# Will this change to a Trainium2 kernel pass its check?

The kernel runs 3 model parts in a row (bertl, mixerl, mpt1b) on the 8 cores of one Trainium2 chip. It is written with Tile and Bass and kept as a source tree under src/, which a build step joins into one file. The check builds it, runs it in the instruction-level simulator with the race detector on, and compares the outputs with a reference. The source before the change passes.

## The change

~~~diff
--- a/src/bertl/attention.py
+++ b/src/bertl/attention.py
@@ -1,55 +1,48 @@
+from itertools import chain
 from src.bertl import inproj, probs, scores
 from src.common.order import run, weave
 from src.common.section import Section
-def _uses(k, s, names, pairs):
-    names = names + [n for n in sorted(k.used, key=str) if isinstance(n, str)]
-    pairs = sorted({*pairs, *(n for n in k.used if not isinstance(n, str))})
-    k.used.clear()
-    for line in (s.pe, s.act, s.dve, s.pool):
-        if line.n:
-            s.ends(line.last(), *(k.a[n] for n in names), *(k.a.pairs[i] for i in pairs))
-def columns_early(k):
+def columns(k):
     nc, a, s = k.nc, k.a, k.s
     out = a.bank(7)[:, :22]
     s.dve.wait(s.pe.mark(nc.tensor.matmul(out, lhsT=a["vecs0"][:], rhs=a["ident"][:22, :22], start=True, stop=True)))
     k.free[7] = s.dve.mark(nc.vector.tensor_copy(out=a["cols0"][:], in_=out))
     s.act.wait(k.free[7])
-QK = ["q0", "q1", "kk", "k0", "k1"]
-def head0(k):
-    with Section(k, "head0") as s:
-        for j in range(3):
-            inproj.flip_tile(k, j)
-        columns_early(k)
-        run(inproj.queries_keys(k, 0, 0))
-        for j in range(3, 5):
-            inproj.flip_tile(k, j)
-        run(inproj.queries_keys(k, 0, 320))
-        _uses(k, s, [f"x{j}" for j in range(5)] + ["xT0", "ident", "wq", "wk", "cols0", "vecs0", "q0", "kk"], range(4))
-def head1(k):
-    with Section(k, "head1") as s:
-        scores.split(k, 0)
-        other = scores.both(k, 0, ((0, 4), (4, 1)))
-        for j in range(5, 8):
-            inproj.flip_tile(k, j, dve=False)
-            run(other, 2)
-        weave(inproj.queries_keys(k, 1, 0), other, 2)
-        for j in range(8, 10):
-            inproj.flip_tile(k, j, dve=False)
-            run(other, 2)
-        weave(inproj.queries_keys(k, 1, 320), other, 2)
-        scores.split(k, 1)
-        run(other)
-        other = scores.both(k, 1, ((0, 1), (1, 4)))
-        for b in range(2):
-            weave(inproj.values(k, b), other, 2)
-        run(other)
-        names = [f"x{j}" for j in range(5, 10)] + ["xT0", "xT1", "ident", "wq", "wk", "wv", "cols0", "v", "bv", "nm", "part"]
-        _uses(k, s, names + QK, range(4))
-def mix(k, chunk):
-    if k.mixing is None:
-        k.mixing = probs.pipeline(k)
-    with Section(k, f"mix{chunk}") as s:
-        while next(k.mixing) < chunk:
+def project(k):
+    flips = lambda tiles, dve: chain(*(inproj.flip_tile(k, j, dve) for j in tiles))
+    run(flips(range(3), True))
+    columns(k)
+    run(inproj.queries_keys(k, 0, 0, dve=True))
+    run(flips((3, 4), True))
+    run(inproj.queries_keys(k, 0, 320, dve=True))
+    other = scores.both(k, 0, ((0, 4), (4, 1)))
+    weave(flips((5, 6, 7), False), other)
+    weave(inproj.queries_keys(k, 1, 0), other)
+    weave(flips((8, 9), False), other)
+    run(other)
+    scores.rows(k)
+    last = inproj.queries_keys(k, 1, 320)
+    run(last, 3)
+    scores.rows(k)
+    run(last)
+    other = scores.both(k, 1, ((0, 1), (1, 4)))
+    weave(inproj.values(k, 0), other)
+    scores.rows(k)
+    weave(inproj.values(k, 1), other, 2)
+    run(other)
+    scores.rows(k)
+def attention(k):
+    a = k.a
+    with Section(k, "attention") as s:
+        project(k)
+        steps = probs.pipeline(k)
+        while next(steps) < 2:
             pass
-        _uses(k, s, [], [])
+        s.ends(s.dve.last(), a["mixA"])
+        run(steps)
+        names = [f"x{j}" for j in range(10)] + [f"p{i}" for i in range(4)]
+        names += ["xT0", "xT1", "ident", "wq", "wk", "wv", "vecs0", "cols0", "q0", "q1", "k0", "k1", "v", "bv", "nm", "part", "ls", "rec"]
+        for line in (s.pe, s.act, s.dve):
+            s.ends(line.last(), *(a[n] for n in names), *a.pairs)
+        s.ends(s.dve.last(), a["mixB"])
 
--- a/src/bertl/inproj.py
+++ b/src/bertl/inproj.py
@@ -21,21 +21,35 @@
             s.act.wait(full)
             k.free[i] = s.act.mark(nc.scalar.copy(out=dst, in_=src))
         k.xt_ready[j].append(k.free[i])
+        yield
 def turn(k):
     k.turns += 1
     return 4 + k.turns % 2
-def queries_keys(k, b, c0):
+def queries_keys(k, b, c0, dve=False):
     nc, a, s = k.nc, k.a, k.s
-    for w, bias, out in (("wq", "b_q", "q0"), ("wk", "b_k", "kk")):
+    cols = slice(b * 640 + c0, b * 640 + c0 + 320)
+    for w, bias, out in (("wq", "b_q", "q"), ("wk", "b_k", "k")):
         i = turn(k)
         bank = a.bank(i)[:, :320]
         s.pe.wait(k.free[i], *(m for j in range(5 if c0 else 3) for m in k.xt_ready[5 * b + j]))
         for n in range(8):
             mm = nc.tensor.matmul(bank, lhsT=a[w][:, n, :], rhs=a[f"xT{b}"][:, n, c0 : c0 + 320], start=n == 0, stop=n == 7)
-        s.act.wait(s.pe.mark(mm))
-        col = a["cols0"][:, COL[bias] : COL[bias] + 1]
-        k.free[i] = s.act.mark(nc.scalar.activation(out=a[out][:, b * 640 + c0 : b * 640 + c0 + 320], in_=bank, func=ACT.Identity, bias=col))
-        k.qk_ready[b] = k.free[i]
+            if n in (2, 5):
+                yield
+        full = s.pe.mark(mm)
+        for h in range(2):
+            hp = slice(64 * h, 64 * h + 64)
+            col = a["cols0"][hp, COL[bias] : COL[bias] + 1]
+            line = s.dve if h and dve else s.act
+            line.wait(full)
+            if h and dve:
+                inst = nc.vector.tensor_scalar(out=a[out + "1"][hp, cols], in0=bank[hp], scalar1=col, scalar2=None, op0=ALU.add)
+            else:
+                inst = nc.scalar.activation(out=a[f"{out}{h}"][hp, cols], in_=bank[hp], func=ACT.Identity, bias=col)
+            k.qk_ready[b, h] = line.mark(inst)
+        if dve:
+            s.pe.wait(k.qk_ready[b, 0])
+        k.free[i] = k.qk_ready[b, 1]
         yield
 def values(k, b):
     nc, a, s = k.nc, k.a, k.s
--- a/src/bertl/plan.py
+++ b/src/bertl/plan.py
@@ -26,9 +26,8 @@
     "wv": (154112, (128, 8, 128), BF, 0, 0),
     "q0": (156160, (128, 1280), BF, 0, 1),
     "q1": (158720, (128, 1280), BF, 0, 1),
-    "kk": (161280, (128, 1280), BF, 0, 1),
-    "k0": (163840, (128, 1280), BF, 0, 1),
-    "k1": (166400, (128, 1280), BF, 0, 1),
+    "k0": (161280, (128, 1280), BF, 0, 1),
+    "k1": (163840, (128, 1280), BF, 0, 1),
     "v": (168960, (128, 10, 256), BF, 0, 1),
     "nm": (174080, (128, 10, 128), BF, 0, 1),
     "mixA": (176640, (128, 8, 96), BF, 0, 1),
--- a/src/bertl/probs.py
+++ b/src/bertl/probs.py
@@ -15,7 +15,6 @@
     s.act.wait(s.pe.mark(mm), k.p_free[slot])
     e = s.act.mark(nc.scalar.activation(out=a[f"p{slot}"][:, :, :w], in_=a.pairs[i][:, :, :w], func=ACT.Exp, scale=0.125))
     k.free[2 * i] = k.free[2 * i + 1] = e
-    k.used |= {f"p{slot}", i, "q0", "q1", "k0", "k1"}
     return e, slot
 def add(k, c, r, e, slot):
     nc, a, s = k.nc, k.a, k.s
@@ -26,17 +25,21 @@
         lhsT = a["v"][:, 5 * b + r, 128 * h : 128 * h + 128]
         mm = nc.tensor.matmul(a.bank(bank + h)[:, :w], lhsT=lhsT, rhs=a[f"p{slot}"][:, h, :w], start=r == 0, stop=r == 4)
     k.p_free[slot] = k.summed = s.pe.mark(mm)
-    k.used |= {f"p{slot}", bank // 2, "v"}
 def divide(k, c):
     nc, a, s = k.nc, k.a, k.s
     _, _, n, group, m0, _ = CHUNKS[c]
     w, bank = n * 128, 4 + 2 * (c % 2)
-    b0, b1, ls, rec = a.bank(bank)[:, :w], a.bank(bank + 1)[:, :w], a["ls"][:64, :w], a["rec"][:, :w]
+    b0, b1, ls, rec = a.bank(bank)[:, :w], a.bank(bank + 1)[:, :w], a["ls"][:, :w], a["rec"][:, :w]
     s.act.wait(k.summed, k.rec_free)
-    s.act.wait(s.act.mark(nc.scalar.activation(out=ls, in_=b0[64:128], func=ACT.Ln)))
-    e = s.act.mark(nc.scalar.activation(out=rec[0:64], in_=ls, func=ACT.Exp, scale=-1.0))
+    m = s.act.mark(nc.scalar.activation(out=ls[0:64], in_=b0[64:128], func=ACT.Ln))
     s.dve.wait(k.summed, k.rec_free)
-    m = s.dve.mark(nc.vector.reciprocal(out=rec[64:128], in_=b1[0:64]))
+    if c < 2:
+        s.act.wait(m)
+        e = s.act.mark(nc.scalar.activation(out=rec[0:64], in_=ls[0:64], func=ACT.Exp, scale=-1.0))
+        m = s.dve.mark(nc.vector.reciprocal(out=rec[64:128], in_=b1[0:64]))
+    else:
+        s.act.wait(s.act.mark(nc.scalar.activation(out=ls[64:128], in_=b1[0:64], func=ACT.Ln)))
+        m = e = s.act.mark(nc.scalar.activation(out=rec, in_=ls, func=ACT.Exp, scale=-1.0))
     view = "p (j s q) -> p j s q"
     out = a["mix" + group][:].rearrange("p s (j q) -> p j s q", q=16)[:, m0 : m0 + n]
     for h, src, wait in ((1, b1, m), (0, b0, e)):
@@ -44,7 +47,6 @@
         s.dve.wait(wait)
         i0, i1 = (x[hp].rearrange(view, s=8, q=16) for x in (src, rec))
         k.free[bank + h] = k.rec_free = s.dve.mark(nc.vector.tensor_tensor(out=out[hp], in0=i0, in1=i1, op=ALU.mult))
-    k.used |= {bank // 2, "ls", "rec", "mix" + group}
 def pipeline(k):
     steps = [(c, r) for c in range(len(CHUNKS)) for r in range(5)]
     made, due, done = [], {}, -1
--- a/src/bertl/scores.py
+++ b/src/bertl/scores.py
@@ -1,22 +1,17 @@
+from src.bertl.inproj import turn
 from src.common.ctx import ALU, AX
-def split(k, b):
-    a, g, s = k.a, k.nc.gpsimd, k.s
-    c = slice(b * 640, (b + 1) * 640)
-    s.pool.wait(k.qk_ready[b])
-    for out, src in ((a["k0"][0:64, c], a["kk"][0:64, c]), (a["k1"][64:128, c], a["kk"][64:128, c]), (a["q1"][:, c], a["q0"][:, c])):
-        k.split_ready[b] = s.pool.mark(g.tensor_copy(out=out, in_=src))
-        s.pool.wait(k.split_ready[b])
 def maxima(k, b, i0, n):
-    nc, a = k.nc, k.a
+    nc, a, s = k.nc, k.a, k.s
     tiles = slice(5 * b + i0, 5 * b + i0 + n)
     keys = b * 640
     for i in range(n + 1):
         for h in range(2):
-            s, hp, bank = k.s, slice(64 * h, 64 * h + 64), a.bank(6 + h)
-            s.pe.wait(k.free[6 + h], k.qk_ready[b])
+            bank = a.bank(6 + h)
+            s.pe.wait(k.free[6 + h], k.qk_ready[b, h])
             for t in range(n) if i == n else (i,):
-                lhsT = a["q0"][hp, (5 * b + i0 + t) * 128 : (5 * b + i0 + t + 1) * 128]
-                out, rhs = (bank, a["kk"][hp, keys : keys + 512]) if i < n else (bank[:, t * 128 : (t + 1) * 128], a["kk"][hp, keys + 512 : keys + 640])
+                lhsT = a[f"q{h}"][:, (5 * b + i0 + t) * 128 : (5 * b + i0 + t + 1) * 128]
+                kh = a[f"k{h}"]
+                out, rhs = (bank, kh[:, keys : keys + 512]) if i < n else (bank[:, t * 128 : (t + 1) * 128], kh[:, keys + 512 : keys + 640])
                 mm = nc.tensor.matmul(out, lhsT=lhsT, rhs=rhs, start=True, stop=True)
             s.dve.wait(s.pe.mark(mm))
             if i < n:
@@ -25,19 +20,21 @@
                 out, src = a["part"][:, tiles, 1 - h, 1], bank[:, : n * 128].rearrange("p (t r) -> p t r", t=n)
             k.free[6 + h] = s.dve.mark(nc.vector.tensor_reduce(out=out, in_=src, axis=AX.X, op=ALU.max))
             yield
-    s = k.s
     s.dve.wait(k.free[6], k.free[7])
     dst = a["nm"][:, tiles, :].rearrange("p t (h z) -> p t h z", h=2)[:, :, :, 0]
     neg = s.dve.mark(nc.vector.tensor_reduce(out=dst, in_=a["part"][:, tiles], axis=AX.X, op=ALU.max, negate=True))
-    s.pe.wait(neg)
+    k.rows_due.append((b, i0, n, neg))
+def rows(k):
+    nc, a, s = k.nc, k.a, k.s
+    b, i0, n, neg = k.rows_due.pop(0)
+    i = turn(k)
+    s.pe.wait(k.free[i], neg)
     for t in range(n):
-        mm = nc.tensor.matmul(a.bank(6)[:, t * 128 : (t + 1) * 128], lhsT=a["nm"][:, 5 * b + i0 + t, :], rhs=a["ident"][:], start=True, stop=True)
-    s.act.wait(s.pe.mark(mm), k.split_ready[b])
+        mm = nc.tensor.matmul(a.bank(i)[:, t * 128 : (t + 1) * 128], lhsT=a["nm"][:, 5 * b + i0 + t, :], rhs=a["ident"][:], start=True, stop=True)
+    s.act.wait(s.pe.mark(mm))
     cols = slice((5 * b + i0) * 128, (5 * b + i0 + n) * 128)
-    nc.scalar.copy(out=a["q0"][64:65, cols], in_=a.bank(6)[64:65, : n * 128])
-    k.free[6] = s.act.mark(nc.scalar.copy(out=a["q1"][0:1, cols], in_=a.bank(6)[0:1, : n * 128]))
-    k.row_ready[b] = k.free[6]
-    yield
+    nc.scalar.copy(out=a["q0"][64:65, cols], in_=a.bank(i)[64:65, : n * 128])
+    k.free[i] = k.row_ready[b] = s.act.mark(nc.scalar.copy(out=a["q1"][0:1, cols], in_=a.bank(i)[0:1, : n * 128]))
 def both(k, b, parts):
     for i0, n in parts:
         yield from maxima(k, b, i0, n)
--- a/src/common/consts.py
+++ b/src/common/consts.py
@@ -8,8 +8,11 @@
         i = s.pool.mark(nc.gpsimd.affine_select(
             out=a["ident"][:], in_=a["ident"][:], compare_op=ALU.not_equal, fill=1.0, base=0, pattern=[[-1, 128]], channel_multiplier=1,
         ))
-        k0, k1 = a["k0"], a["k1"]
-        for ap, value in ((a["nm"][:], 0.0), (a["v"][:], 1.0), (k0[64:128], 0.0), (k1[0:64], 0.0), (k0[64:65], 1.0), (k1[0:1], 1.0)):
+        q0, q1, k0, k1 = (a[n] for n in ("q0", "q1", "k0", "k1"))
+        for ap, value in (
+            (q0[64:128], 0.0), (q1[0:64], 0.0), (k0[64:128], 0.0), (k1[0:64], 0.0), (k0[64:65], 1.0), (k1[0:1], 1.0),
+            (a["nm"][:], 0.0), (a["v"][:], 1.0),
+        ):
             zeros = s.pool.mark(nc.gpsimd.memset(ap, value))
             s.pool.wait(zeros)
         nc.vector.memset(a["ones"][:], 1.0)
@@ -23,7 +26,7 @@
             for j in range(tiles):
                 m = s.dve.mark(nc.vector.tensor_copy(out=a[name][:, j, 16 * j : 16 * j + 16], in_=a["s16"][:]))
         s.ends(m, *(a[n] for n in ("ident", "ones", "s16", "selA", "selB")))
-        s.ends(zeros, *(a[n] for n in ("nm", "v", "k0", "k1")))
+        s.ends(zeros, q0, q1, k0, k1, a["nm"], a["v"])
 def columns(k, vecs, cols, bank):
     nc, a = k.nc, k.a
     at = a[vecs].shape[0]
--- a/src/common/ctx.py
+++ b/src/common/ctx.py
@@ -12,7 +12,6 @@
         self.free = [None] * 8
         self.turns = self.pair_turn = self.p_turn = self.unit = 0
         self.p_free = [None] * 4
-        self.used = set()
-        self.xt_ready, self.qk_ready, self.v_ready, self.split_ready, self.row_ready = {}, {}, {}, {}, {}
-        self.mixing = self.summed = self.rec_free = None
+        self.xt_ready, self.qk_ready, self.v_ready, self.row_ready, self.rows_due = {}, {}, {}, {}, []
+        self.summed = self.rec_free = None
 
--- a/src/schedule.py
+++ b/src/schedule.py
@@ -1,4 +1,5 @@
-from src.bertl import attention, rows
+from src.bertl import rows
+from src.bertl.attention import attention
 from src.bertl import config as bertl
 from src.bertl import loads as bertl_loads
 from src.bertl import plan as bertl_plan
@@ -51,13 +52,10 @@
 def first_link(k):
     a = k.a
     with Link(k, "attention", 4, [a[n][:] for n in ("recvA", "recvB", "allxA0", "allxA1")]) as link:
-        attention.head0(k)
-        attention.head1(k)
         rows.residual(k)
         rows.biases(k)
-        attention.mix(k, 2)
+        attention(k)
         link.scatter(a["recvA"][:], a["mixA"][:], "R p S t -> S p R t")
-        attention.mix(k, 3)
         k.nc.scalar.preload_act_table_set("gelu_apprx_tanh_and_others")
         link.scatter(a["recvB"][:], a["mixB"][:], "R p S t -> S p R t")
         rows.out_proj(k, "A")
~~~

## Review

The diff merges the sections head0, head1 and mix into one Section named attention, and drops the k.used bookkeeping. Which lines of src/ define Section or call its ends, and which lines use names the change removes, such as kk, split_ready, used, mixing, head0 and columns_early?

~~~text
$ grep -rnE 'class Section|Section\(|\bkk\b|split_ready|k\.used|self\.used|mixing|head0|head1|columns_early|\.ends\(' src
src/mpt1b/rows.py:9:    with Section(k, "mpt_norm") as s:
src/mpt1b/rows.py:13:        s.ends(m, x, ln, a["pn"])
src/mpt1b/rows.py:16:    with Section(k, "mpt_flip") as s:
src/mpt1b/rows.py:28:            s.ends(e, a["pnT"], a.pairs[2])
src/mpt1b/rows.py:29:        s.ends(full, a["pn"], a["ident"])
src/mpt1b/rows.py:32:    with Section(k, "mpt_gains") as s:
src/mpt1b/rows.py:40:        s.ends(s.act.last(), a["phT"], a["palln"], a["cols1"])
src/mpt1b/rows.py:41:        s.ends(s.dve.last(), a["phT"], a["palln"], a["cols1"])
src/mpt1b/rows.py:45:    with Section(k, f"finish_p{i}") as s:
src/mpt1b/rows.py:53:        s.ends(full, a["ident"], a["y1"], a["s16"], a[f"prp{i}"])
src/mpt1b/rows.py:54:        s.ends(e, a[f"y2_{i}"], a.pairs[2 + i % 4 // 2])
src/bertl/inproj.py:29:    for w, bias, out in (("wq", "b_q", "q0"), ("wk", "b_k", "kk")):
src/bertl/probs.py:18:    k.used |= {f"p{slot}", i, "q0", "q1", "k0", "k1"}
src/bertl/probs.py:29:    k.used |= {f"p{slot}", bank // 2, "v"}
src/bertl/probs.py:47:    k.used |= {bank // 2, "ls", "rec", "mix" + group}
src/bertl/rows.py:9:    with Section(k, "residual") as s:
src/bertl/rows.py:13:        s.ends(m, a["xbA"], a["xbB"], a["xoA"], a["xoB"], a["r_bo"])
src/bertl/rows.py:16:    with Section(k, "biases") as s:
src/bertl/rows.py:18:        s.ends(m, a["r_bab"], a["r_ba"], a["r_bd"])
src/bertl/rows.py:23:    with Section(k, "out_proj" + g) as s:
src/bertl/rows.py:37:        s.ends(full, a["recv" + g], a["wo"])
src/bertl/rows.py:38:        s.ends(m, a.pairs[pair], a["xb" + g], a[sn], a[f"ln{i}"], a["nrm" + g])
src/bertl/rows.py:44:    with Section(k, "flip" + g) as s:
src/bertl/rows.py:47:            s.ends(m, x1T, a.pairs[pair], a["cols0"])
src/bertl/rows.py:48:        s.ends(s.pe.last(), a["nrm" + g], a["ident"])
src/bertl/rows.py:55:    with Section(k, "keep" + g) as s:
src/bertl/rows.py:62:            s.ends(m, a["hi"], a["lo"])
src/bertl/rows.py:63:        s.ends(m, a[sn], a[tn], a[f"ln{i}"], a["r_ga"], a["r_bab"])
src/bertl/rows.py:70:    with Section(k, "add_up" + g) as s:
src/bertl/rows.py:77:        s.ends(m, a.pairs[pair], *(a[src] for _, src in parts))
src/bertl/rows.py:79:            s.ends(m, a["sel" + g])
src/bertl/rows.py:81:            s.ends(m, a["ident"])
src/bertl/rows.py:88:    with Section(k, "second_norm" + g) as s:
src/bertl/rows.py:100:        s.ends(m, a.pairs[pair], ln, a[tn], y0, a["r_gm"], a["r_bm"], *([a[sn]] if g == "B" else []))
src/bertl/plan.py:29:    "kk": (161280, (128, 1280), BF, 0, 1),
src/bertl/attention.py:5:    names = names + [n for n in sorted(k.used, key=str) if isinstance(n, str)]
src/bertl/attention.py:6:    pairs = sorted({*pairs, *(n for n in k.used if not isinstance(n, str))})
src/bertl/attention.py:7:    k.used.clear()
src/bertl/attention.py:10:            s.ends(line.last(), *(k.a[n] for n in names), *(k.a.pairs[i] for i in pairs))
src/bertl/attention.py:11:def columns_early(k):
(93 lines in all)
~~~

That list was cut at 40 of 93 lines: it showed rows.py sections ending their tiles, old k.used writers in probs.py, but not the class Section. The attention.py import names src.common.section. What does section.py hold: how do the class, its ends, mark, wait and last work?

~~~text
$ grep -rnE . src/common/section.py
1:class Line:
2:    def __init__(self, section, eng, sem):
3:        self.section, self.eng, self.sem, self.n, self.seen = section, eng, sem, 0, {}
4:    def mark(self, inst):
5:        inst.then_inc(self.sem, 1)
6:        self.n += 1
7:        return self, self.n
8:    def wait(self, *marks):
9:        for m in marks:
10:            if m is not None and m[0].section is self.section and self.seen.get(m[0], 0) < m[1]:
11:                self.eng.wait_ge(m[0].sem, m[1])
12:                self.seen[m[0]] = m[1]
13:    def last(self):
14:        return (self, self.n) if self.n else None
15:class Sems:
16:    def __init__(self, tc):
17:        names = ("pe", "act", "dve", "pool")
18:        self.sets = [{n: tc.alloc_semaphore(f"{n}_{i}") for n in names} for i in range(3)]
19:        self.turn = 0
20:    def take(self):
21:        self.turn += 1
22:        return self.sets[self.turn % len(self.sets)]
23:class Section:
24:    def __init__(self, k, name):
25:        self.k, self.name = k, name
26:    def __enter__(self):
27:        nc, sems = self.k.nc, self.k.sems.take()
28:        self.pe = Line(self, nc.tensor, sems["pe"])
29:        self.act = Line(self, nc.scalar, sems["act"])
30:        self.dve = Line(self, nc.vector, sems["dve"])
31:        self.pool = Line(self, nc.gpsimd, sems["pool"])
32:        self.done = {}
33:        self.k.s = self
34:        self.guard = self.k.tc.tile_critical(name=self.name, done=self.done)
35:        self.guard.__enter__()
36:        return self
37:    def ends(self, mark, *tensors):
38:        if mark[0].section is self:
39:            self.done.setdefault((mark[0].sem, mark[1]), []).extend(t[:] for t in tensors)
40:    def __exit__(self, *exc):
(45 lines in all)
~~~

The first list placed the tile kk in src/bertl/plan.py line 29, and the diff moves k0 and k1 there to 161280 and 163840. Which tiles lie near these bytes, with which sizes, and how long do they live?

~~~text
$ cat -n src/bertl/plan.py | sed -n '1,80p'
1	from src.common.ctx import BF, F32
2	PLAN = {
3	    "part": (4384, (128, 10, 2, 2), F32, 0, 1),
4	    "bv": (4544, (128, 128), BF, 0, 0),
5	    "wo": (34816, (128, 8, 1024), BF, 0, 1),
6	    "hi": (34816, (96, 1024), BF, 2, 3),
7	    "lo": (36864, (96, 1024), BF, 2, 3),
8	    "hidB": (38912, (128, 4, 4, 128), BF, 3, 4),
9	    "wu": (51200, (128, 8, 512), BF, 0, 3),
10	    "wd": (59392, (128, 4, 1024), BF, 0, 4),
11	    "recvA": (86016, (128, 8, 96), BF, 0, 1),
12	    "recvB": (87552, (128, 8, 64), BF, 0, 1),
13	    "y0B": (86016, (64, 1024), BF, 4, 4),
14	    "allxA0": (88576, (128, 8, 8, 48), BF, 0, 2),
15	    "allxA1": (94720, (128, 8, 8, 48), BF, 0, 2),
16	    "allxB": (100864, (128, 8, 8, 64), BF, 1, 3),
17	    "xT0": (129536, (128, 8, 640), BF, 0, 0),
18	    "xT1": (139776, (128, 8, 640), BF, 0, 0),
19	    "s": (133632, (128, 1024), F32, 1, 2),
20	    "t": (137728, (128, 1024), F32, 1, 4),
21	    "s2": (141824, (128, 1024), F32, 1, 4),
22	    "x1TA": (145920, (128, 2, 8, 48), BF, 1, 1),
23	    "t2": (145920, (128, 1024), F32, 2, 4),
24	    "wq": (150016, (128, 8, 128), BF, 0, 0),
25	    "wk": (152064, (128, 8, 128), BF, 0, 0),
26	    "wv": (154112, (128, 8, 128), BF, 0, 0),
27	    "q0": (156160, (128, 1280), BF, 0, 1),
28	    "q1": (158720, (128, 1280), BF, 0, 1),
29	    "kk": (161280, (128, 1280), BF, 0, 1),
30	    "k0": (163840, (128, 1280), BF, 0, 1),
31	    "k1": (166400, (128, 1280), BF, 0, 1),
32	    "v": (168960, (128, 10, 256), BF, 0, 1),
33	    "nm": (174080, (128, 10, 128), BF, 0, 1),
34	    "mixA": (176640, (128, 8, 96), BF, 0, 1),
35	    "mixB": (178176, (128, 8, 64), BF, 0, 1),
36	    "xbA": (183808, (96, 1024), F32, 0, 1),
37	    "xbB": (187904, (64, 1024), F32, 0, 1),
38	    "xoA": (192000, (96, 1024), BF, 0, 0),
39	    "xoB": (194048, (64, 1024), BF, 0, 0),
40	    "nrmB": (192000, (64, 1024), BF, 1, 2),
41	    "nrmA": (196096, (96, 1024), BF, 1, 1),
42	    "r_bab": (198144, (96, 1024), F32, 0, 2),
43	    "x1TB": (202240, (128, 8, 64), BF, 2, 2),
44	    "hidA0": (203264, (128, 4, 3, 128), BF, 2, 2),
45	    "hidA1": (206336, (128, 4, 3, 128), BF, 2, 2),
46	    "y0A": (209408, (96, 1024), BF, 2, 4),
47	}
48	for _i, _n in enumerate(("bo", "ga", "ba", "gm", "bm", "bd")):
49	    PLAN["r_" + _n] = (67584 + 2048 * _i, (96, 1024), BF, 0, 4 if _n in ("gm", "bm") else 2)
50	for _i in range(4):
51	    PLAN[f"p{_i}"] = (109056 + 2048 * _i, (128, 2, 512), BF, 1, 1)
52	PLAN["ls"] = (117248, (128, 512), F32, 1, 1)
53	PLAN["rec"] = (119296, (128, 512), F32, 1, 1)
54	for _j in range(10):
55	    PLAN[f"x{_j}"] = (109056 + 2048 * _j, (128, 1024), BF, 0, 0)
56	for _j in range(6):
57	    PLAN[f"part{_j}"] = (109056 + 2048 * _j, (128, 1024), BF, 2, 3)
58	    PLAN[f"rp{_j}"] = (121344 + 2048 * _j, (128, 1024), BF, 1, 3)
59	for _j in range(4):
60	    PLAN[f"part{6 + _j}"] = (43008 + 2048 * _j, (128, 1024), BF, 3, 4)
61	    PLAN[f"rp{6 + _j}"] = (100864 + 2048 * _j, (128, 1024), BF, 4, 4)
~~~

section.py lines 8 to 12 drop a wait whose mark belongs to another section, and lines 37 to 39 collect ends into done. plan.py places p0 to p3, ls and rec at 109056 to 119296, over x0 to x5, yet one section now uses both. What does the exit of the section do with semaphores and done?

~~~text
$ cat -n src/common/section.py | sed -n '36,45p'
36	        return self
37	    def ends(self, mark, *tensors):
38	        if mark[0].section is self:
39	            self.done.setdefault((mark[0].sem, mark[1]), []).extend(t[:] for t in tensors)
40	    def __exit__(self, *exc):
41	        if exc[0] is None:
42	            for line in (self.pe, self.act, self.dve, self.pool):
43	                if line.n:
44	                    self.done.setdefault((line.sem, line.n), [])
45	        return self.guard.__exit__(*exc)
~~~

The plan lines shown carry an offset, a shape, a type and two stage numbers, with x tiles ending at stage 0 and p tiles starting at stage 1. Which code of src/common reads PLAN, and where are tiles allocated and looked up?

~~~text
$ grep -rnE 'PLAN|class |stage|def __getitem__|release|\.pairs|\.bank =|def bank|tile_pool|\.tile\(' src/common
src/common/flip.py:6:        bank = a.pairs[pair][:, half, : 4 * rows]
src/common/warm.py:6:        out = a.pairs[pair][:, 0, :].rearrange("p (a b) -> p a b", a=4)
src/common/warm.py:9:        s.ends(s.pe.mark(mm), a["ones"], a.pairs[pair])
src/common/section.py:1:class Line:
src/common/section.py:15:class Sems:
src/common/section.py:23:class Section:
src/common/ctx.py:8:class Ctx:
src/common/arena.py:26:class Arena:
src/common/arena.py:30:        self.pairs = [nc.alloc_psum_tensor(f"pair{i}", [128, 2, 512], F32) for i in range(4)]
src/common/arena.py:31:    def __getitem__(self, name):
src/common/arena.py:36:    def bank(self, i):
src/common/arena.py:37:        return self.pairs[i // 2][:, i % 2, :]
src/common/stream.py:2:class Stream:
src/common/mlp.py:12:        bank = a.pairs[i][:, 0, :n]
src/common/mlp.py:21:        s.ends(e, a.pairs[i], hid, *([cols] if cols is not None else []))
src/common/mlp.py:28:            bank = a.pairs[i][:, n, :]
src/common/mlp.py:36:            s.ends(e, a.pairs[i], part)
src/common/consts.py:35:        s.ends(m, a[vecs], a[cols], a["ident"], a.pairs[bank // 2])
src/common/plan.py:2:PLAN = {
src/common/plan.py:14:    PLAN[f"ln{_i}"] = (3616 + 96 * _i, (128, 24), F32, 0, 5)
src/common/exchange.py:2:class Link:
~~~

Section exit adds each used line's last count to done with an empty list, unless ends has already put it there; no clear of semaphores was shown. The grep pointed to the class Arena in src/common/arena.py from line 26. Does Arena place tiles by raw offset?

~~~text
$ cat -n src/common/arena.py | sed -n '1,40p'
1	from src.common.ctx import BF, F32
2	BASE = 16512
3	SIZE = 212800
4	BYTES = {BF: 2, F32: 4}
5	def plan_of(layers):
6	    plan = {}
7	    for rows in layers:
8	        for name, row in rows.items():
9	            assert name not in plan, name
10	            plan[name] = row
11	    return plan
12	def check(plan):
13	    spans = []
14	    for name, (off, shape, dt, first, last) in plan.items():
15	        size = BYTES[dt]
16	        for n in shape[1:]:
17	            size *= n
18	        assert off % 32 == 0 and off + size <= SIZE, (name, off, size)
19	        spans.append((off, off + size, first, last, name))
20	    spans.sort()
21	    for i, (lo, hi, first, last, name) in enumerate(spans):
22	        for lo2, hi2, first2, last2, name2 in spans[i + 1 :]:
23	            if lo2 >= hi:
24	                break
25	            assert last < first2 or last2 < first, f"{name} [{lo}, {hi}) and {name2} [{lo2}, {hi2}) share bytes in one phase"
26	class Arena:
27	    def __init__(self, nc, plan):
28	        check(plan)
29	        self.nc, self.plan, self.placed = nc, plan, {}
30	        self.pairs = [nc.alloc_psum_tensor(f"pair{i}", [128, 2, 512], F32) for i in range(4)]
31	    def __getitem__(self, name):
32	        if name not in self.placed:
33	            off, shape, dt, _, _ = self.plan[name]
34	            self.placed[name] = self.nc.alloc_sbuf_tensor_at(name, list(shape), dt, offset=BASE + off)
35	        return self.placed[name]
36	    def bank(self, i):
37	        return self.pairs[i // 2][:, i % 2, :]
~~~

Section.__enter__ calls tile_critical with done. Hazards named now: x and p bytes shared inside one section, cross-section waits dropped, semaphore reuse, and q or k halves before memset. Where do lib/concourse files define tile_critical?

~~~text
$ grep -rnE tile_critical lib/concourse
(library or docs, not printed)
~~~

arena.py places tiles at raw offsets, so bytes depend on order alone; lib grep pointed to tile_rust.pyi line 849. New hazard from the diff: columns writes cols0 on DVE and lets just ACT wait, while queries_keys now reads cols0 on DVE too. What do the docs say of order between two instructions of one engine?

~~~text
$ grep -rnE '[Ss]ame.engine|own engine|same queue|in order|pipelin|scalar1|race detector|back.to.back|tile_critical' docs
(library or docs, not printed)
~~~

Hazards so far: the cols0 read on DVE, banks shared by flips, columns, projection and rows, and tiles p0 to p3 over x0 to x3. The diff's hunk in src/bertl/inproj.py begins at line 21. Which banks and waits does flip_tile use, and does a wait there carry the cols0 mark to DVE or PE?

~~~text
$ cat -n src/bertl/inproj.py | sed -n '1,60p'
1	from src.bertl.config import COL
2	from src.common.ctx import ACT, ALU
3	def flip_tile(k, j, dve=True):
4	    nc, a, s = k.nc, k.a, k.s
5	    x, out = a[f"x{j}"], a[f"xT{j // 5}"]
6	    c = slice(j % 5 * 128, (j % 5 + 1) * 128)
7	    k.xt_ready[j] = []
8	    for half in range(2):
9	        i = 2 * (j % 2) + half
10	        bank = a.bank(i)
11	        s.pe.wait(k.free[i])
12	        for n in range(4):
13	            f = 4 * half + n
14	            mm = nc.tensor.matmul(bank[:, n * 128 : (n + 1) * 128], lhsT=x[:, f::8], rhs=a["ident"][:], start=True, stop=True)
15	        full = s.pe.mark(mm)
16	        src, dst = bank.rearrange("p (n t) -> p n t", n=4), out[:, 4 * half : 4 * half + 4, c]
17	        if half and dve:
18	            s.dve.wait(full)
19	            k.free[i] = s.dve.mark(nc.vector.tensor_copy(out=dst, in_=src))
20	        else:
21	            s.act.wait(full)
22	            k.free[i] = s.act.mark(nc.scalar.copy(out=dst, in_=src))
23	        k.xt_ready[j].append(k.free[i])
24	def turn(k):
25	    k.turns += 1
26	    return 4 + k.turns % 2
27	def queries_keys(k, b, c0):
28	    nc, a, s = k.nc, k.a, k.s
29	    for w, bias, out in (("wq", "b_q", "q0"), ("wk", "b_k", "kk")):
30	        i = turn(k)
31	        bank = a.bank(i)[:, :320]
32	        s.pe.wait(k.free[i], *(m for j in range(5 if c0 else 3) for m in k.xt_ready[5 * b + j]))
33	        for n in range(8):
34	            mm = nc.tensor.matmul(bank, lhsT=a[w][:, n, :], rhs=a[f"xT{b}"][:, n, c0 : c0 + 320], start=n == 0, stop=n == 7)
35	        s.act.wait(s.pe.mark(mm))
36	        col = a["cols0"][:, COL[bias] : COL[bias] + 1]
37	        k.free[i] = s.act.mark(nc.scalar.activation(out=a[out][:, b * 640 + c0 : b * 640 + c0 + 320], in_=bank, func=ACT.Identity, bias=col))
38	        k.qk_ready[b] = k.free[i]
39	        yield
40	def values(k, b):
41	    nc, a, s = k.nc, k.a, k.s
42	    for t0, n in ((0, 4), (4, 1)):
43	        i = turn(k)
44	        bank = a.bank(i)
45	        s.pe.wait(k.free[i], *(m for j in range(5) for m in k.xt_ready[5 * b + j]))
46	        for t in range(n):
47	            for f in range(8):
48	                lhsT = a[f"xT{b}"][:, f, (t0 + t) * 128 : (t0 + t + 1) * 128]
49	                mm = nc.tensor.matmul(bank[:, t * 128 : (t + 1) * 128], lhsT=lhsT, rhs=a["wv"][:, f, :], start=f == 0, stop=f == 7)
50	            if t < n - 1:
51	                yield
52	        s.dve.wait(s.pe.mark(mm))
53	        src = bank[:, : n * 128].rearrange("p (t h e) -> p t h e", t=n, h=2)
54	        bias = a["bv"][:].rearrange("p (h e) -> p h e", h=2).unsqueeze(1).broadcast_to([128, n, 2, 64])
55	        dst = a["v"][:, 5 * b + t0 : 5 * b + t0 + n, :].rearrange("p t (x e) -> p t x e", x=4)[:, :, 0:4:3, :]
56	        k.free[i] = s.dve.mark(nc.vector.tensor_tensor(out=dst, in0=src, in1=bias, op=ALU.add))
57	        k.v_ready[b] = k.free[i]
58	        yield
~~~

inproj.py lines 9, 11, 23, 26 and 32 show flips on banks 0 to 3 and projection on 4 and 5 with waits on flip marks, none on the bank 7 mark of columns, so PE carries no cols0 mark to DVE there. The docs grep pointed to 02-vector-engine.md lines 313 to 355. When is a DVE instruction held until earlier ones finish?

~~~text
$ cat -n docs/trainium-docs/engines/02-vector-engine.md | sed -n '311,362p'
(library or docs, not printed)
~~~

By the page's model, for which it knows of no vendor source, a Vector instruction is held until all earlier ones have finished if, among other cases, an input starts in another quadrant than the known start of the first input from that memory in the last instruction that read it; the cols0 copy reads PSUM from partition 0, the q1 add from partition 64. Which lib lines say whether the race detector counts such a hold as order for a same-engine read after write?

~~~text
$ grep -rnE '\bheld\b.*(instruction|Vector|DVE|order|finish|quadrant)|same.engine.*(race|RAW|read.after|order)|(race|RAW|read.after).*same.engine|start_quadrant|fn held|def held' lib/concourse
(library or docs, not printed)
~~~

Those lib lines did not show whether the race detector counts a held Vector instruction as ordered. The gpsimd page at line 145, in an earlier list, mentioned an unwaited pair. Which docs lines tell how the race detector treats two accesses by one engine with no semaphore between, such as the cols0 copy and its DVE read?

~~~text
$ grep -rnE '[Rr]ace detect.*(engine|order|wait|pair|held|semaphore)|(engine|order|wait|held).*[Rr]ace detect|unwaited|detect_race' docs
(library or docs, not printed)
~~~

The docs lines did not say outright whether a held Vector instruction counts as ordered for the detector; 02-vector-engine.md line 325 leaves the semaphore for a same-engine read after write to the author of raw code; one DVE operation in between or strict ordering also removed the stale reads measured there. src/bertl/probs.py stayed unread beyond the diff. Does the run report a race, first of all on cols0?

## Verdict

1. The change merges head0, head1 and mix into one section, drops the Pool copies of kk, and for batch 0 lets DVE write q1 and k1 with a bias from cols0.
2. Before, columns_early wrote cols0 on DVE and ACT waited for it (s.act.wait(k.free[7])); the projection in inproj.py lines 35 to 37 read cols0 on ACT, so that wait covered the readers there.
3. Now columns keeps that ACT wait, but queries_keys gives the first DVE tensor_scalar a wait for full alone. Line.wait (section.py lines 8 to 12) adds just the marks it is given. The PE instructions behind full wait for k.free of bank 5 and xt_ready of flips 0 to 2 (lines 9, 26, 32), whose copies stand before columns, so nothing carries the cols0 mark to DVE. The following k1 add is covered: PE waits for qk_ready[0, 0], an ACT mark after the cols0 wait.
4. The Vector page says the drain does not make such a read safe, as measured in the default ordering mode for two consecutive DVE operations with no semaphore between. Its hold rule, with PSUM starts 0 then 64, could order it in hardware; whether the detector counts that stays open.
5. Bytes of x0 to x5 under p0 to p3, ls and rec: ACT and DVE wait for PE marks behind the flips, in the diff's lines, so this likely holds.
6. Open: bank, row_ready and v_ready waits in unread lines of probs.py, and the done coverage. The cols0 read weighs most and likely fires as a data race.

Forecast: data race.

## The check

~~~text
tile_stack_bertl_mixerl_mpt1b.py: 32 modules, 1146 lines
E   concourse.bass_interp.WorkerRaceCondition: Worker process crashed during simulation: 1 (exit code 1), 2 (exit code 1), 3 (exit code 1), 4 (exit code 1), 5 (exit code 1), 6 (exit code 1), 7 (exit code 1), 8 (exit code 1)
E   Worker 1 raised bass_rust.RaceCondition: Serialization hazard (Pool instruction with Q7 core 4 writing SBUF partitions 64-79 then Pool instruction with Q7 core 0 writing SBUF partitions 64-79): the earlier instruction is Pool instruction #7 and engine Pool is only synchronized with Pool instructions through #5 when the current instruction issues; two Q7 cores both reading, or both writing, the same 16 SBUF partitions at the same time can corrupt data and hang the Pool engine (seen on trn2 hardware). Make the Pool engine wait for the earlier instruction's completion before it issues the current one.
E   Earlier instruction:
E   I-181 :  PL TensorScalarAffineSelect out=[dt.bfloat16@timed_kernel/ident_178_set:[[128, 128], [1, 128]]] in=[R[Pool_val_1065353216_182], dt.bfloat16@timed_kernel/ident_178_set:[[128, 128], [1, 128]]] base=0 pattern=[[-1, 128]] channel_multiplier=1 compare_op=AluOpType.not_equal fill_value=nan  update:S[pool_1]++1 layer=timed_kernel
E   Current instruction:
E   I-190 :  PL Memset out=[dt.bfloat16@timed_kernel/q0_184_set+81920:[[1280, 64], [1, 1280]]] mode=Const constant=0  update:S[pool_1]++1 layer=timed_kernel
E   (The other workers' errors are in this exception's `raised`, and on stderr.)
1 failed
~~~

## Finding the cause

The verdict's class held but its place did not: the message names Pool, with affine_select of ident (I-181) and the memset of q0 from partition 64 (I-190) unordered, not cols0. The diff's hunk in consts.py puts new memsets of q0 and q1 first and moves those of nm and v to the end. Which Pool instructions stand between the two, and which waits does Pool make there?

~~~text
$ cat -n src/common/consts.py | sed -n '1,42p'
1	from src.common.ctx import ALU, AX
2	from src.common.section import Section
3	def matrices(k):
4	    nc, a = k.nc, k.a
5	    with Section(k, "matrices") as s:
6	        z = s.pool.mark(nc.gpsimd.memset(a["ident"][:], 0.0))
7	        s.pool.wait(z)
8	        i = s.pool.mark(nc.gpsimd.affine_select(
9	            out=a["ident"][:], in_=a["ident"][:], compare_op=ALU.not_equal, fill=1.0, base=0, pattern=[[-1, 128]], channel_multiplier=1,
10	        ))
11	        q0, q1, k0, k1 = (a[n] for n in ("q0", "q1", "k0", "k1"))
12	        for ap, value in (
13	            (q0[64:128], 0.0), (q1[0:64], 0.0), (k0[64:128], 0.0), (k1[0:64], 0.0), (k0[64:65], 1.0), (k1[0:1], 1.0),
14	            (a["nm"][:], 0.0), (a["v"][:], 1.0),
15	        ):
16	            zeros = s.pool.mark(nc.gpsimd.memset(ap, value))
17	            s.pool.wait(zeros)
18	        nc.vector.memset(a["ones"][:], 1.0)
19	        nc.vector.memset(a["selA"][:], 0.0)
20	        z2 = s.dve.mark(nc.vector.memset(a["selB"][:], 0.0))
21	        s.dve.wait(i)
22	        with nc.allow_low_precision("sums of one 1.0"):
23	            r = s.dve.mark(nc.vector.tensor_reduce(out=a["s16"][:], in_=a["ident"][:].rearrange("p (r q) -> p q r", q=16), axis=AX.X, op=ALU.add))
24	        s.dve.wait(r, z2)
25	        for name, tiles in (("selA", 6), ("selB", 4)):
26	            for j in range(tiles):
27	                m = s.dve.mark(nc.vector.tensor_copy(out=a[name][:, j, 16 * j : 16 * j + 16], in_=a["s16"][:]))
28	        s.ends(m, *(a[n] for n in ("ident", "ones", "s16", "selA", "selB")))
29	        s.ends(zeros, q0, q1, k0, k1, a["nm"], a["v"])
30	def columns(k, vecs, cols, bank):
31	    nc, a = k.nc, k.a
32	    at = a[vecs].shape[0]
33	    with Section(k, "columns") as s:
34	        out = a.bank(bank)[:, :at]
35	        m = s.pe.mark(nc.tensor.matmul(out, lhsT=a[vecs][:], rhs=a["ident"][:at, :at], start=True, stop=True))
36	        s.dve.wait(m)
37	        m = s.dve.mark(nc.vector.tensor_copy(out=a[cols][:], in_=out))
38	        s.ends(m, a[vecs], a[cols], a["ident"], a.pairs[bank // 2])
~~~

The message says that Pool is only synchronized through instruction 5 while the earlier one is Pool instruction 7. A remaining hazard is the first DVE read of cols0. What does check.log hold of other workers' errors, and does any line name cols0 or another engine?

~~~text
$ grep -rnE 'hazard|RaceCondition|cols0|I-[0-9]+ :|synchronized' check.log
29:bass_rust.RaceCondition: Serialization hazard (Pool instruction with Q7 core 4 writing SBUF partitions 64-79 then Pool instruction with Q7 core 0 writing SBUF partitions 64-79): the earlier instruction is Pool instruction #7 and engine Pool is only synchronized with Pool instructions through #5 when the current inst
31:I-181 :  PL TensorScalarAffineSelect out=[dt.bfloat16@timed_kernel/ident_178_set:[[128, 128], [1, 128]]] in=[R[Pool_val_1065353216_182], dt.bfloat16@timed_kernel/ident_178_set:[[128, 128], [1, 128]]] base=0 pattern=[[-1, 128]] channel_multiplier=1 compare_op=AluOpType.not_equal fill_value=nan  update:S[pool_1]++1 la
33:I-190 :  PL Memset out=[dt.bfloat16@timed_kernel/q0_184_set+81920:[[1280, 64], [1, 1280]]] mode=Const constant=0  update:S[pool_1]++1 layer=timed_kernel
47:bass_rust.RaceCondition: Serialization hazard (Pool instruction with Q7 core 4 writing SBUF partitions 64-79 then Pool instruction with Q7 core 0 writing SBUF partitions 64-79): the earlier instruction is Pool instruction #7 and engine Pool is only synchronized with Pool instructions through #5 when the current inst
49:I-181 :  PL TensorScalarAffineSelect out=[dt.bfloat16@timed_kernel/ident_178_set:[[128, 128], [1, 128]]] in=[R[Pool_val_1065353216_182], dt.bfloat16@timed_kernel/ident_178_set:[[128, 128], [1, 128]]] base=0 pattern=[[-1, 128]] channel_multiplier=1 compare_op=AluOpType.not_equal fill_value=nan  update:S[pool_1]++1 la
51:I-190 :  PL Memset out=[dt.bfloat16@timed_kernel/q0_184_set+81920:[[1280, 64], [1, 1280]]] mode=Const constant=0  update:S[pool_1]++1 layer=timed_kernel
65:bass_rust.RaceCondition: Serialization hazard (Pool instruction with Q7 core 4 writing SBUF partitions 64-79 then Pool instruction with Q7 core 0 writing SBUF partitions 64-79): the earlier instruction is Pool instruction #7 and engine Pool is only synchronized with Pool instructions through #5 when the current inst
67:I-181 :  PL TensorScalarAffineSelect out=[dt.bfloat16@timed_kernel/ident_178_set:[[128, 128], [1, 128]]] in=[R[Pool_val_1065353216_182], dt.bfloat16@timed_kernel/ident_178_set:[[128, 128], [1, 128]]] base=0 pattern=[[-1, 128]] channel_multiplier=1 compare_op=AluOpType.not_equal fill_value=nan  update:S[pool_1]++1 la
69:I-190 :  PL Memset out=[dt.bfloat16@timed_kernel/q0_184_set+81920:[[1280, 64], [1, 1280]]] mode=Const constant=0  update:S[pool_1]++1 layer=timed_kernel
83:bass_rust.RaceCondition: Serialization hazard (Pool instruction with Q7 core 4 writing SBUF partitions 64-79 then Pool instruction with Q7 core 0 writing SBUF partitions 64-79): the earlier instruction is Pool instruction #7 and engine Pool is only synchronized with Pool instructions through #5 when the current inst
[cut]
~~~

The message speaks of a Q7 core 4 and a Q7 core 0 writing the same partitions. The gpsimd page at line 145, in an earlier list, is about unwaited Pool pairs. Which docs lines say how Pool instructions map partitions to Q7 cores?

~~~text
$ grep -rnE 'Q7 core|[Ss]erialization hazard|same 16 SBUF|start partition.*(Pool|GpSimd)' docs/trainium-docs/engines/04-gpsimd-engine.md
(library or docs, not printed)
~~~

The last list pointed to 04-gpsimd-engine.md line 133 on unordered Pool cores; the lines of check.log printed before the cut show this one pair, and no cols0. consts.py lines 8 to 17 put no wait between affine_select and the memset of q0. What does the page say of one Pool instruction after another?

~~~text
$ cat -n docs/trainium-docs/engines/04-gpsimd-engine.md | sed -n '126,148p'
(library or docs, not printed)
~~~

The page says that in raw Bass one Pool instruction after another does not order the Q7 cores, and asks for a wait on the earlier one's completion semaphore where the later one reads partitions that a different core wrote in the Pool instruction just before it. The message itself assigns the q0 write at partitions 64 to 79 to core 0. Does a Pool wait on the affine_select mark clear this pair, and does another hazard follow?

The message names Pool instruction 7, the affine_select that writes ident on all 128 partitions, and the memset of q0 from partition 64. In src/common/consts.py, line 8 issues affine_select with mark i, and Pool does not wait for i; the loop at lines 12 to 17 waits after each memset, so the first memset follows affine_select unguarded. The change put q0[64:128] first. In affine_select Q7 core 4 writes partitions 64 to 79, in the memset of 64 partitions core 0 writes them, and nothing orders the two cores. Before the change the first memset was nm on all 128 partitions, where each core likely stays on its own partitions, and the wait after nm stood before k0[64:128]. The new list, with q0[64:128] at its head, set the race off.

~~~diff
--- a/src/common/consts.py
+++ b/src/common/consts.py
@@ -8,6 +8,7 @@
         i = s.pool.mark(nc.gpsimd.affine_select(
             out=a["ident"][:], in_=a["ident"][:], compare_op=ALU.not_equal, fill=1.0, base=0, pattern=[[-1, 128]], channel_multiplier=1,
         ))
+        s.pool.wait(i)
         q0, q1, k0, k1 = (a[n] for n in ("q0", "q1", "k0", "k1"))
         for ap, value in (
             (q0[64:128], 0.0), (q1[0:64], 0.0), (k0[64:128], 0.0), (k1[0:64], 0.0), (k0[64:65], 1.0), (k1[0:1], 1.0),
~~~

The Pool pair of affine_select and the q0 memset is likely gone, since Pool then waits for mark i before the first memset. The kernel likely passes if the detector counts the quadrant hold as order for the DVE read of cols0; otherwise a race on cols0 is the likely next message.

~~~text
tile_stack_bertl_mixerl_mpt1b.py: 32 modules, 1147 lines
E   concourse.bass_interp.WorkerRaceCondition: Worker process crashed during simulation: 1 (exit code 1), 2 (exit code 1), 3 (exit code 1), 4 (exit code 1), 5 (exit code 1), 6 (exit code 1), 7 (exit code 1), 8 (exit code 1)
E   Worker 1 raised bass_rust.RaceCondition: Single-core race (core 0)
E   READ(timed_kernel/cols0_464) without proper synchronization with prior op WRITE(timed_kernel/cols0_464) which is DVE instruction #18, but this READ is only synchronized with DVE instructions through #17.
E   Prior Instruction I-465 : DVE TensorCopy wait:S[pe_2]>=1 out=[dt.float32@timed_kernel/cols0_464_set:[[22, 128], [1, 22]]] in=[dt.float32@pair3_set+512:[[1024, 128], [1, 22]]]  update:S[dve_2]++1 layer=timed_kernel
E   Current Instruction I-482 : DVE TensorScalarPtr wait:S[pool_1]>=10 out=[dt.bfloat16@timed_kernel/q1_186_set+81920:[[1280, 64], [1, 320]]] in=[dt.float32@pair2_set+66048:[[1024, 64], [1, 320]], dt.float32@timed_kernel/cols0_464_set+1408:[[22, 64], [1, 1]]] op0=AluOpType.add reverse0=False op1=AluOpType.bypass reverse1=False apply_transpose=False is_tensor_scalar_addr=False is_scalar_tensor_tensor=False is_tensor_tensor_scan=False negate_second_output=False  update:S[dve_2]++1 layer=timed_kernel
E   Prior WRITE AP: PhysicalAccessPattern(ap=[[22, 128], [1, 22]], offset=0, dtype=dt.float32, dynamic_ap_info=None, memref='timed_kernel/cols0_464', memsetref='timed_kernel/cols0_464_set', shape_register=None, bass_ap=None)
E   Current READ AP: PhysicalAccessPattern(ap=[[22, 64], [1, 1]], offset=1408, dtype=dt.float32, dynamic_ap_info=None, memref='timed_kernel/cols0_464', memsetref='timed_kernel/cols0_464_set', shape_register=None, bass_ap=None)
E   Shadow view of prior WRITE:108
E   Shadow view of current READ:135
E   Prior Instruction Traceback:
E     File "test_sim_stack_bertl_mixerl_mpt1b.py", line 1161, in test_tile_stack_bertl_mixerl_mpt1b
E       _rtest()
E     File "test_sim_stack_bertl_mixerl_mpt1b.py", line 867, in test_tile_stack_bertl_mixerl_mpt1b
E       _ret = tile_stack_bertl_mixerl_mpt1b_kernel(tc, ins, outs)
E     File "src/main.py:6, in tile_stack_bertl_mixerl_mpt1b_kernel
E       schedule__run(tc, ins, outs)
E     File "src/schedule.py:37, in schedule__run
E       schedule__first_link(k)
E     File "src/schedule.py:57, in schedule__first_link
E       bertl_attention__attention(k)
E     File "src/bertl/attention.py:37, in bertl_attention__attention
E       bertl_attention__project(k)
E     File "src/bertl/attention.py:14, in bertl_attention__project
E       bertl_attention__columns(k)
E     File "src/bertl/attention.py:9, in bertl_attention__columns
E       k.free[7] = s.dve.mark(nc.vector.tensor_copy(out=a["cols0"][:], in_=out))
E   Current Instruction Traceback:
E     File "test_sim_stack_bertl_mixerl_mpt1b.py", line 1161, in test_tile_stack_bertl_mixerl_mpt1b
E       _rtest()
E     File "test_sim_stack_bertl_mixerl_mpt1b.py", line 867, in test_tile_stack_bertl_mixerl_mpt1b
E       _ret = tile_stack_bertl_mixerl_mpt1b_kernel(tc, ins, outs)
E     File "src/main.py:6, in tile_stack_bertl_mixerl_mpt1b_kernel
E       schedule__run(tc, ins, outs)
E     File "src/schedule.py:37, in schedule__run
E       schedule__first_link(k)
E     File "src/schedule.py:57, in schedule__first_link
E       bertl_attention__attention(k)
E     File "src/bertl/attention.py:37, in bertl_attention__attention
E       bertl_attention__project(k)
E     File "src/bertl/attention.py:15, in bertl_attention__project
...
E     File "src/bertl/inproj.py:46, in bertl_inproj__queries_keys
E       inst = nc.vector.tensor_scalar(out=a[out + "1"][hp, cols], in0=bank[hp], scalar1=col, scalar2=None, op0=common_ctx__ALU.add)
E   caused by RuntimeError: in instruction I-482: OpDebugInfo(OpDebugInfoData { op_name: None, tensorizer_id: None, filename: Some("tile_stack_bertl_mixerl_mpt1b.py"), lineno: Some(130), bass_funcname: Some("bertl_inproj__queries_keys"), kernel_name: Some("test_tile_stack_bertl_mixerl_mpt1b:timed_kernel"), 
E   (The other workers' errors are in this exception's `raised`, and on stderr.)
1 failed
~~~

The wait on i cleared the Pool pair, and the next message is the cols0 read on DVE (I-482) after the DVE copy (I-465), so the detector did not count the quadrant hold as order. The waits in src/bertl/probs.py are open. Do score and add wait for bank, row_ready and v_ready marks now that one section holds them?

~~~text
$ cat -n src/bertl/probs.py | sed -n '1,72p'
1	from src.common.ctx import ACT, ALU
2	LAG = 2
3	CHUNKS = ((0, 0, 3, "A", 0, 2), (0, 3, 2, "A", 3, 1), (1, 0, 1, "A", 5, 0), (1, 1, 4, "B", 0, 0))
4	def score(k, c, r):
5	    nc, a, s = k.nc, k.a, k.s
6	    b, t0, n = CHUNKS[c][:3]
7	    w = n * 128
8	    cols = slice((5 * b + t0) * 128, (5 * b + t0 + n) * 128)
9	    keys = slice((5 * b + r) * 128, (5 * b + r + 1) * 128)
10	    i = k.pair_turn = (k.pair_turn + 1) % 2
11	    slot = k.p_turn = (k.p_turn + 1) % 4
12	    s.pe.wait(k.free[2 * i], k.row_ready[b])
13	    for h in range(2):
14	        mm = nc.tensor.matmul(a.pairs[i][:, h, :w], lhsT=a[f"k{h}"][:, keys], rhs=a[f"q{h}"][:, cols], start=True, stop=True)
15	    s.act.wait(s.pe.mark(mm), k.p_free[slot])
16	    e = s.act.mark(nc.scalar.activation(out=a[f"p{slot}"][:, :, :w], in_=a.pairs[i][:, :, :w], func=ACT.Exp, scale=0.125))
17	    k.free[2 * i] = k.free[2 * i + 1] = e
18	    return e, slot
19	def add(k, c, r, e, slot):
20	    nc, a, s = k.nc, k.a, k.s
21	    b, _, n = CHUNKS[c][:3]
22	    w, bank = n * 128, 4 + 2 * (c % 2)
23	    s.pe.wait(e, k.free[bank], k.free[bank + 1], k.v_ready[b])
24	    for h in range(2):
25	        lhsT = a["v"][:, 5 * b + r, 128 * h : 128 * h + 128]
26	        mm = nc.tensor.matmul(a.bank(bank + h)[:, :w], lhsT=lhsT, rhs=a[f"p{slot}"][:, h, :w], start=r == 0, stop=r == 4)
27	    k.p_free[slot] = k.summed = s.pe.mark(mm)
28	def divide(k, c):
29	    nc, a, s = k.nc, k.a, k.s
30	    _, _, n, group, m0, _ = CHUNKS[c]
31	    w, bank = n * 128, 4 + 2 * (c % 2)
32	    b0, b1, ls, rec = a.bank(bank)[:, :w], a.bank(bank + 1)[:, :w], a["ls"][:, :w], a["rec"][:, :w]
33	    s.act.wait(k.summed, k.rec_free)
34	    m = s.act.mark(nc.scalar.activation(out=ls[0:64], in_=b0[64:128], func=ACT.Ln))
35	    s.dve.wait(k.summed, k.rec_free)
36	    if c < 2:
37	        s.act.wait(m)
38	        e = s.act.mark(nc.scalar.activation(out=rec[0:64], in_=ls[0:64], func=ACT.Exp, scale=-1.0))
39	        m = s.dve.mark(nc.vector.reciprocal(out=rec[64:128], in_=b1[0:64]))
40	    else:
41	        s.act.wait(s.act.mark(nc.scalar.activation(out=ls[64:128], in_=b1[0:64], func=ACT.Ln)))
42	        m = e = s.act.mark(nc.scalar.activation(out=rec, in_=ls, func=ACT.Exp, scale=-1.0))
43	    view = "p (j s q) -> p j s q"
44	    out = a["mix" + group][:].rearrange("p s (j q) -> p j s q", q=16)[:, m0 : m0 + n]
45	    for h, src, wait in ((1, b1, m), (0, b0, e)):
46	        hp = slice(64 * h, 64 * h + 64)
47	        s.dve.wait(wait)
48	        i0, i1 = (x[hp].rearrange(view, s=8, q=16) for x in (src, rec))
49	        k.free[bank + h] = k.rec_free = s.dve.mark(nc.vector.tensor_tensor(out=out[hp], in0=i0, in1=i1, op=ALU.mult))
50	def pipeline(k):
51	    steps = [(c, r) for c in range(len(CHUNKS)) for r in range(5)]
52	    made, due, done = [], {}, -1
53	    for i in range(len(steps) + LAG):
54	        if i < len(steps):
55	            made.append(score(k, *steps[i]))
56	        if i >= LAG:
57	            c, r = steps[i - LAG]
58	            add(k, c, r, *made[i - LAG])
59	            if r == 4:
60	                due[i + CHUNKS[c][5]] = c
61	        if i in due:
62	            done = due[i]
63	            divide(k, done)
64	        yield done
~~~

The message's trace names attention.py line 9 for the copy and inproj.py line 46 for the read. Which waits do columns in src/bertl/attention.py and its caller project give DVE between the copy of cols0 and the first queries_keys?

~~~text
$ cat -n src/bertl/attention.py | sed -n '1,48p'
1	from itertools import chain
2	from src.bertl import inproj, probs, scores
3	from src.common.order import run, weave
4	from src.common.section import Section
5	def columns(k):
6	    nc, a, s = k.nc, k.a, k.s
7	    out = a.bank(7)[:, :22]
8	    s.dve.wait(s.pe.mark(nc.tensor.matmul(out, lhsT=a["vecs0"][:], rhs=a["ident"][:22, :22], start=True, stop=True)))
9	    k.free[7] = s.dve.mark(nc.vector.tensor_copy(out=a["cols0"][:], in_=out))
10	    s.act.wait(k.free[7])
11	def project(k):
12	    flips = lambda tiles, dve: chain(*(inproj.flip_tile(k, j, dve) for j in tiles))
13	    run(flips(range(3), True))
14	    columns(k)
15	    run(inproj.queries_keys(k, 0, 0, dve=True))
16	    run(flips((3, 4), True))
17	    run(inproj.queries_keys(k, 0, 320, dve=True))
18	    other = scores.both(k, 0, ((0, 4), (4, 1)))
19	    weave(flips((5, 6, 7), False), other)
20	    weave(inproj.queries_keys(k, 1, 0), other)
21	    weave(flips((8, 9), False), other)
22	    run(other)
23	    scores.rows(k)
24	    last = inproj.queries_keys(k, 1, 320)
25	    run(last, 3)
26	    scores.rows(k)
27	    run(last)
28	    other = scores.both(k, 1, ((0, 1), (1, 4)))
29	    weave(inproj.values(k, 0), other)
30	    scores.rows(k)
31	    weave(inproj.values(k, 1), other, 2)
32	    run(other)
33	    scores.rows(k)
34	def attention(k):
35	    a = k.a
36	    with Section(k, "attention") as s:
37	        project(k)
38	        steps = probs.pipeline(k)
39	        while next(steps) < 2:
40	            pass
41	        s.ends(s.dve.last(), a["mixA"])
42	        run(steps)
43	        names = [f"x{j}" for j in range(10)] + [f"p{i}" for i in range(4)]
44	        names += ["xT0", "xT1", "ident", "wq", "wk", "wv", "vecs0", "cols0", "q0", "q1", "k0", "k1", "v", "bv", "nm", "part", "ls", "rec"]
45	        for line in (s.pe, s.act, s.dve):
46	            s.ends(line.last(), *(a[n] for n in names), *a.pairs)
47	        s.ends(s.dve.last(), a["mixB"])
~~~

The lines showed score waiting for k.free and row_ready (line 12) and add for both bank marks and v_ready (line 23), so those waits are there. In columns, line 10 of attention.py has ACT alone wait for the copy of cols0. Does a DVE wait for its own mark there clear the race?

The message names DVE instruction 18 (I-465), the tensor_copy that writes cols0 at src/bertl/attention.py line 9, and I-482, the tensor_scalar at src/bertl/inproj.py line 46 that reads cols0 from partition 64 on as its scalar and writes q1, synchronized with DVE just through instruction 17. The copy has mark k.free[7], and line 10 has ACT wait for it. Line 15 then runs queries_keys with dve=True, where the code gives DVE a wait for full and no other. PE reaches full after waits for the flip copies, which DVE and ACT issued before the cols0 copy, so full carries no order after it. In this run program order on DVE did not count as completion. The new dve=True branch in queries_keys, which for batch 0 gives the bias adds into q1 and k1 to DVE, set it off.

~~~diff
--- a/src/bertl/attention.py
+++ b/src/bertl/attention.py
@@ -8,6 +8,7 @@
     s.dve.wait(s.pe.mark(nc.tensor.matmul(out, lhsT=a["vecs0"][:], rhs=a["ident"][:22, :22], start=True, stop=True)))
     k.free[7] = s.dve.mark(nc.vector.tensor_copy(out=a["cols0"][:], in_=out))
     s.act.wait(k.free[7])
+    s.dve.wait(k.free[7])
 def project(k):
     flips = lambda tiles, dve: chain(*(inproj.flip_tile(k, j, dve) for j in tiles))
     run(flips(range(3), True))
~~~

The cols0 race is likely gone, since DVE then waits for its copy before the first bias add. The bank, row and value waits read in probs.py likely hold in the merged section, so the kernel likely passes; another hazard in code not read in full remains possible.

~~~text
tile_stack_bertl_mixerl_mpt1b.py: 32 modules, 1148 lines
Relative error of output 0 in the simulator: 3.112e-03
Relative error of output 1 in the simulator: 4.528e-03
Relative error of output 2 in the simulator: 5.285e-03
1 passed
~~~

The fix was run again with one part left out at a time (lines of the changed kernel):
- src/bertl/attention.py:11: needed; without it: E   concourse.bass_interp.WorkerRaceCondition: Worker process crashed during simulation: 1 (exit code 1), 2 (exit code 1), 3 (exit code 1), 4 (exit code 1), 5 (exit code 1), 6 (exit code 1), 7 (exit c
- src/common/consts.py:11: needed; without it: E   concourse.bass_interp.WorkerRaceCondition: Worker process crashed during simulation: 1 (exit code 1), 2 (exit code 1), 3 (exit code 1), 4 (exit code 1), 5 (exit code 1), 6 (exit code 1), 7 (exit c

## Why

Two same-engine pairs lack a wait. In src/common/consts.py the memset of q0[64:128] now comes directly after the affine_select of ident with no Pool wait for its mark; the first run reports Q7 cores 4 and 0 writing partitions 64-79. With that wait, the second run reports DVE's add into q1 reading cols0 unsynchronized with DVE's own copy in columns, where ACT alone waited for k.free[7]. With both waits the kernel passes; leaving out either brings back a WorkerRaceCondition.

The first try added only the Pool wait, so the cols0 read still had no DVE wait for the copy.

In these runs the q0 memset and cols0 read failed on program order alone and held once their engine waited for the earlier mark; before the change, the full-height nm memset held after affine_select without one.

Read before the verdict: src/bertl/plan.py:1-80, src/common/section.py:36-45, src/common/arena.py:1-40, src/bertl/inproj.py:1-60, docs/trainium-docs/engines/02-vector-engine.md:311-362.
